# Will this change to a Trainium2 kernel pass its check?

The kernel runs 3 model parts in a row (gemma1b, dsv2, olmo1) on the 8 cores of one Trainium2 chip. It is written with Tile and Bass and kept as a source tree under src/, which a build step joins into one file. The check builds it, runs it in the instruction-level simulator with the race detector on, and compares the outputs with a reference. The source before the change passes.

## The change

~~~diff
--- a/src/common/exchange.py
+++ b/src/common/exchange.py
@@ -2,7 +2,7 @@
 from concourse.libnrt import get_dma_mask_from_physical, logical_to_physical_core_id, PhysicalAddress
 CHIP = [list(range(8))]
 class Round:
-    OPEN = 3
+    OPEN = 5
     def __init__(self, tc, into):
         self.tc, self.into, self.open = tc, into, []
     def __enter__(self):
--- a/src/dsv2/attn_out.py
+++ b/src/dsv2/attn_out.py
@@ -7,9 +7,9 @@
     a, z = (FIRST, OWN) if second else (0, FIRST)
     t = z - a
     parts, n = ((m.sums0, m.sums1), SPLIT) if second else ((m.sumsx,), TILES)
-    sq, out, root = (m.sqb, m.h2b, m.rsb) if second else (m.sqa, m.h2a, m.rsa)
-    banks, total = ((b[7], b[5]), b[6]) if second else ((b[0],), b[1])
-    uses = [*parts, m.x1, sq, root, out, m.y0a, c.ident, c.ones, c.gain, c.eps, total, *banks] + [m.hall2a, m.ha] * second
+    sq, outs, root = (m.sqb, (m.h2b0, m.h2b1), m.rsb) if second else (m.sqa, (m.h2a,), m.rsa)
+    banks, total = ((b[2], b[4]), b[5]) if second else ((b[0],), b[1])
+    uses = [*parts, m.x1, sq, root, *outs, m.y0a, c.ident, c.ones, c.gain, c.eps, total, *banks] + [m.hall2a, m.ha] * second
     with lanes.section("dsv2.attn_out", uses) as s:
         pe, act, dve = s.pe, s.act, s.dve
         s.warm()
@@ -28,8 +28,7 @@
             squared.append(act.up(norms.squares(nc, sq[:, tiles, :], m.x1[:, tiles, a:z])))
             nc.vector.wait_ge(dve.sem, x1)
             gains = norms.over_tokens(gain(c, "dsv2_g_m")[:, tiles], t)
-            sent = dve.up(nc.vector.tensor_tensor(out[:, tiles, :], m.x1[:, tiles, a:z], gains, ALU.mult))
-        s.free(dve, sent, out)
+            s.free(dve, dve.up(nc.vector.tensor_tensor(outs[i][:], m.x1[:, tiles, a:z], gains, ALU.mult)), outs[i])
         if second:
             s.free(dve, ffn_pack(nc, s, m), m.ha)
         for k in range(TILES):
--- a/src/dsv2/ffn.py
+++ b/src/dsv2/ffn.py
@@ -59,10 +59,9 @@
 def pack(nc, s, m):
     return s.dve.up(nc.vector.tensor_copy(m.ha[:].rearrange("p n (c t) -> p c n t", c=8), m.hall2a[:]))
 def pack_more(env, m):
-    for half, out in enumerate((m.hb0, m.hb1)):
-        with env.lanes.section("dsv2.pack_more", [m.hall2b, out]) as s:
-            tiles = slice(SPLIT * half, SPLIT * half + SPLIT)
-            s.dve.up(env.nc.vector.tensor_copy(out[:].rearrange("p n (c t) -> p c n t", c=8), m.hall2b[:, :, tiles, :]))
+    for arrived, out in ((m.hall2b0, m.hb0), (m.hall2b1, m.hb1)):
+        with env.lanes.section("dsv2.pack_more", [arrived, out]) as s:
+            s.dve.up(env.nc.vector.tensor_copy(out[:].rearrange("p n (c t) -> p c n t", c=8), arrived[:]))
 def lift_piece(env, m, first, last, split=0):
     nc, banks = env.nc, env.banks[:6] if split else env.banks[5 : 5 + min(3, last - first)]
     with env.lanes.section("dsv2.lift", [m.hb0, m.hb1, m.gate0, m.gate1, m.up0, m.up1, m.rootsb, m.act, m.hidb, *banks]) as s:
--- a/src/dsv2/plan.py
+++ b/src/dsv2/plan.py
@@ -46,13 +46,15 @@
     "sums1": (A + 27712, [128, 8, 8, 26], BF16),
     "x1": (A + 32480, [128, 16, 32], F32),
     "h2a": (A + 16352, [128, 16, 6], BF16),
-    "h2b": (A + 16544, [128, 16, 26], BF16),
+    "h2b0": (A + 16544, [128, 8, 26], BF16),
+    "h2b1": (A + 16960, [128, 8, 26], BF16),
     "rsa": (A + 13280, [128, 6], F32),
     "rsb": (A + 13312, [128, 26], F32),
     "rootsa": (CONST + 6112, [128, 8, 6], F32),
     "rootsb": (CONST + 2592, [128, 8, 26], F32),
     "hall2a": (A + 3328, [128, 8, 16, 6], BF16),
-    "hall2b": (A + 4864, [128, 8, 16, 26], BF16),
+    "hall2b0": (A + 4864, [128, 8, 8, 26], BF16),
+    "hall2b1": (A + 8192, [128, 8, 8, 26], BF16),
     "ha": (A + 17504, [128, 16, 48], BF16),
     "hb0": (A + 37088, [128, 8, 208], BF16),
     "hb1": (A + 40416, [128, 8, 208], BF16),
--- a/src/gemma1b/plan.py
+++ b/src/gemma1b/plan.py
@@ -65,7 +65,7 @@
     "partb": (A, [128, 8, 9, 16], BF16),
     "sumsa0": (A + 20544, [128, 8, 5, 32], BF16),
     "sumsa1": (A + 23104, [128, 8, 4, 32], BF16),
-    "sumsb": (A + 49792, [128, 8, 9, 16], BF16),
+    "sumsb": (W + 140800, [128, 8, 9, 16], BF16),
     "fold": (A + 11520, [128, 9, 32], F32),
     "fsq": (A + 12672, [128, 9, 32], BF16),
     "nat": (A + 20736, [128, 1152], BF16),
--- a/src/schedule.py
+++ b/src/schedule.py
@@ -112,7 +112,6 @@
         stream.gate()
         stream.batch(lifts[0])
         g_ffn.lift_waiting(env, g, 0, 1, 2)
-        warm.section(env, env.banks[7], 4)
         g_fold.start(env, g, 0)
         g_fold.start(env, g, 1)
         g_fold.finish(env, g, False, d.y0a)
@@ -140,7 +139,8 @@
     d_scores.run(env, d, g_ffn.lower_waiting(env, g))
 def dsv2_out(env, d, g, o):
     stream = env.stream
-    with Round(env.tc, [d.sumsx[:], d.sums0[:], d.sums1[:], d.hall2a[:], d.hall2b[:], g.sumsb[:], d.rootsa[:], d.rootsb[:]]) as r:
+    into = [d.sumsx[:], d.sums0[:], d.sums1[:], d.hall2a[:], d.hall2b0[:], d.hall2b1[:], d.rootsa[:], d.rootsb[:], g.sumsb[:]]
+    with Round(env.tc, into) as r:
         d_mix.start(env, d)
         r.scatter(0, d.partx[:])
         d_mix.products(env, d, 0)
@@ -150,12 +150,13 @@
         d_attn_out.run(env, d, False)
         r.gather(3, d.h2a[:])
         r.gather(6, d.rsa[:], "R p t -> S p R t")
+        d_attn_out.run(env, d, True)
+        r.gather(4, d.h2b0[:])
+        r.gather(5, d.h2b1[:])
+        r.gather(7, d.rsb[:], "R p t -> S p R t")
+        stream.sent(env.lanes)
         g_ffn.leave_lower(env, g)
-        r.scatter(5, g.partb[:])
-        d_attn_out.run(env, d, True)
-        r.gather(4, d.h2b[:])
-        r.gather(7, d.rsb[:], "R p t -> S p R t")
-        stream.sent(env.lanes)
+        r.scatter(8, g.partb[:])
         env.nc.scalar.preload_act_table_set(SILU)
         d_ffn.lift(env, d)
 def dsv2_ffn(env, d, g, o):
@@ -164,16 +165,10 @@
     stream.batch(*d_layer.lower_loads(env, d))
     more = o_layer.loads(env, o)
     stream.run((more["k"][:2], more["k"][2:]))
-    env.nc.scalar.preload_act_table_set(LOG_EXP)
-    warm.section(env, env.banks[7], 6)
-    g_fold.start(env, g)
     d_ffn.pack_more(env, d)
-    g_fold.finish(env, g, True, env.c.y0t)
-    env.nc.scalar.preload_act_table_set(SILU)
-    warm.section(env, env.banks[6], 4)
     d_ffn.lift_piece(env, d, 0, 3, split=SPLIT)
     d_ffn.lower(env, d)
-    g_output.rows(env, g)
+    g_fold.start(env, g)
 def settle(env, *last):
     env.nc.sync.clobber_nop([env.nc.sync.lower_ap(t[:]) for t in last])
 def tail(env, g, d, o, outs):
@@ -186,8 +181,6 @@
         env.stream.gate()
         more = o_layer.loads(env, o)
         env.stream.run((more["qkv"][:1], more["qkv"][1:]))
-        g_output.own(env, g, y0)
-        r.to_rank0(6, g.nat[:48, :], g_output.place(y0))
         d_ffn.lift_piece(env, d, 3, 6)
         nc.scalar.preload_act_table_set(LOG_EXP)
         d_fold.first(env, d)
@@ -200,8 +193,12 @@
         env.stream.run((more["v"][:2], more["v"][2:], more["wo"]))
         r.scatter(5, d.y1t[:, :, 0:6].rearrange("p (s n) t -> p s n t", s=8))
         o_scores.prepare(env, o)
+        g_fold.finish(env, g, True, env.c.y0t)
         for chunk in range(4):
             o_cache.run(env, o, chunk)
+        g_output.rows(env, g)
+        g_output.own(env, g, y0)
+        r.to_rank0(6, g.nat[:48, :], g_output.place(y0))
         d_ffn.lower_piece(env, d, 0, 4)
         o_token.run(env, o)
         d_ffn.lower_piece(env, d, 4, 9)
@@ -219,10 +216,10 @@
         r.to_rank0(7, d.nat0[:32, :], g_output.place(y1[0]))
         on_rank0(tc, lambda: d_output.store(env, y1, 0, outs[1]))
         d_fold.second(env, d, 1)
+        o_output.project(env, o)
+        r.to_rank0(9, o.y[:48, :], o_output.place(o.rows))
         d_output.rows(env, d, 1, outs[1], g_output.place)
         r.to_rank0(8, d.nat1[:32, :], g_output.place(y1[1]))
-        o_output.project(env, o)
-        r.to_rank0(9, o.y[:48, :], o_output.place(o.rows))
         o_output.store_own(env, o, outs[2])
         settle(env, d.sumsa, d.down, o.hall, o.mix, d.nat0, d.sumsb0, d.sumsb1, o.pt, o.p, o.new, o.st, o.s, o.hp, o.t, o.inv, o.vt, o.qr, o.prod,
                d.hidb, d.partb0, d.partb1, o.k0, o.k1, o.k2, o.k3, o.v0, o.v1, o.v2, o.v3, o.wq, o.wk, o.wv, *env.banks[:6])
~~~

## Review

What order do the last parts of the schedule give from dsv2_out on, where the gemma1b fold, rows and the sends move?

~~~text
$ cat -n src/schedule.py | sed -n '138,217p'
138	        d_keys.run(env, d)
139	    env.nc.gpsimd.tensor_copy(env.c.y0t[:, :, :OWN], d.y0a[:])
140	    d_scores.run(env, d, g_ffn.lower_waiting(env, g))
141	def dsv2_out(env, d, g, o):
142	    stream = env.stream
143	    with Round(env.tc, [d.sumsx[:], d.sums0[:], d.sums1[:], d.hall2a[:], d.hall2b[:], g.sumsb[:], d.rootsa[:], d.rootsb[:]]) as r:
144	        d_mix.start(env, d)
145	        r.scatter(0, d.partx[:])
146	        d_mix.products(env, d, 0)
147	        r.scatter(1, d.part0[:])
148	        d_mix.products(env, d, 1)
149	        r.scatter(2, d.part1[:])
150	        d_attn_out.run(env, d, False)
151	        r.gather(3, d.h2a[:])
152	        r.gather(6, d.rsa[:], "R p t -> S p R t")
153	        g_ffn.leave_lower(env, g)
154	        r.scatter(5, g.partb[:])
155	        d_attn_out.run(env, d, True)
156	        r.gather(4, d.h2b[:])
157	        r.gather(7, d.rsb[:], "R p t -> S p R t")
158	        stream.sent(env.lanes)
159	        env.nc.scalar.preload_act_table_set(SILU)
160	        d_ffn.lift(env, d)
161	def dsv2_ffn(env, d, g, o):
162	    stream = env.stream
163	    stream.gate()
164	    stream.batch(*d_layer.lower_loads(env, d))
165	    more = o_layer.loads(env, o)
166	    stream.run((more["k"][:2], more["k"][2:]))
167	    env.nc.scalar.preload_act_table_set(LOG_EXP)
168	    warm.section(env, env.banks[7], 6)
169	    g_fold.start(env, g)
170	    d_ffn.pack_more(env, d)
171	    g_fold.finish(env, g, True, env.c.y0t)
172	    env.nc.scalar.preload_act_table_set(SILU)
173	    warm.section(env, env.banks[6], 4)
174	    d_ffn.lift_piece(env, d, 0, 3, split=SPLIT)
175	    d_ffn.lower(env, d)
176	    g_output.rows(env, g)
177	def settle(env, *last):
178	    env.nc.sync.clobber_nop([env.nc.sync.lower_ap(t[:]) for t in last])
179	def tail(env, g, d, o, outs):
180	    nc, tc = env.nc, env.tc
181	    y0, y1 = g_output.buffer(env), d_output.buffers(env)
182	    into = [d.sumsa[:], o.hall[:], o.mixall[:], d.sumsb0[:], d.sumsb1[:], o.res[:], y0[:], y1[0][:], y1[1][:], o.rows[:], o.roots[:]]
183	    with Round(tc, into) as r:
184	        r.scatter(0, d.parta[:])
185	        env.stream.sent(env.lanes)
186	        env.stream.gate()
187	        more = o_layer.loads(env, o)
188	        env.stream.run((more["qkv"][:1], more["qkv"][1:]))
189	        g_output.own(env, g, y0)
190	        r.to_rank0(6, g.nat[:48, :], g_output.place(y0))
191	        d_ffn.lift_piece(env, d, 3, 6)
192	        nc.scalar.preload_act_table_set(LOG_EXP)
193	        d_fold.first(env, d)
194	        o_entry.start(env, o, d.y1t)
195	        r.gather(1, o.h[:])
196	        o_entry.finish(env, o)
197	        r.gather(10, o.rs[:], "R p t -> S p R t")
198	        env.stream.sent(env.lanes)
199	        env.stream.gate()
200	        env.stream.run((more["v"][:2], more["v"][2:], more["wo"]))
201	        r.scatter(5, d.y1t[:, :, 0:6].rearrange("p (s n) t -> p s n t", s=8))
202	        o_scores.prepare(env, o)
203	        for chunk in range(4):
204	            o_cache.run(env, o, chunk)
205	        d_ffn.lower_piece(env, d, 0, 4)
206	        o_token.run(env, o)
207	        d_ffn.lower_piece(env, d, 4, 9)
208	        r.scatter(3, d.partb0[:])
209	        d_ffn.lower_piece(env, d, 9, 14, o_scores.products(env, o, each=4))
210	        o_scores.weights(env, o)
211	        d_ffn.lower_piece(env, d, 14, 16)
212	        r.scatter(4, d.partb1[:])
213	        o_scores.flip(env, o)
214	        o_mix.run(env, o)
215	        r.gather(2, o.mix[:])
216	        on_rank0(tc, lambda: g_output.store(env, y0, outs[0], after=r.last_send()))
217	        d_fold.second(env, d, 0)
~~~

The schedule lines do not place memory. Where does the dsv2 plan put the tiles near h2b, hall2b and their neighbours?

~~~text
$ cat -n src/dsv2/plan.py | sed -n '1,80p'
1	from src.common.arena import BF16, CONST, F32, WEIGHT as W, WORK as A
2	TABLE = {
3	    "wkv": (W + 69312, [128, 16, 576], BF16),
4	    "wq": (W + 87744, [128, 16, 384], BF16),
5	    "wqr": (W + 100032, [128, 9, 128], BF16),
6	    "lift": (W + 104128, [128, 4, 512], BF16),
7	    "wo": (W + 108224, [128, 2, 2048], BF16),
8	    "gate0": (W + 116480, [128, 5568], BF16),
9	    "gate1": (W + 127616, [128, 5568], BF16),
10	    "up0": (W, [128, 5568], BF16),
11	    "up1": (W + 11136, [128, 5568], BF16),
12	    "down": (W + 22272, [128, 6, 2048], BF16),
13	    "wtmp": (A + 39712, [128, 2, 384], F32),
14	    "y0a": (CONST + 5536, [128, 9, 32], BF16),
15	    "yall": (W + 138752, [128, 8, 9, 32], BF16),
16	    "sqall": (W + 143360, [128, 9, 256], BF16),
17	    "rsq": (A + 53952, [128, 2], F32),
18	    "yg": (A + 25152, [128, 16, 32], BF16),
19	    "sq": (A + 15328, [128, 9, 32], BF16),
20	    "sqa": (A + 15328, [128, 16, 6], BF16),
21	    "sqb": (A + 15520, [128, 16, 26], BF16),
22	    "lv": (A + 13280, [128, 4, 256], BF16),
23	    "rs": (A + 17376, [128, 32], F32),
24	    "lat": (A + 17504, [128, 5, 32], BF16),
25	    "latg": (A + 17824, [128, 4, 32], F32),
26	    "lsq": (A + 18336, [128, 4, 32], BF16),
27	    "lrs": (A + 18592, [128, 32], F32),
28	    "mixa": (A + 18720, [128, 2, 48], BF16),
29	    "mixb": (A + 18912, [128, 2, 208], BF16),
30	    "latall": (A + 29920, [128, 8, 5, 32], BF16),
31	    "q": (A + 32480, [128, 3, 256], BF16),
32	    "kn": (A + 34016, [128, 2, 256], BF16),
33	    "kr": (A + 16352, [128, 2, 256], BF16),
34	    "v": (A + 36064, [128, 2, 256], BF16),
35	    "t": (A + 47008, [128, 2, 256], F32),
36	    "kt": (A + 20736, [128, 2, 256], F32),
37	    "sm": (W + 146944, [128, 4, 256], F32),
38	    "st": (A + 53888, [128, 16], F32),
39	    "p": (W + 138752, [128, 4, 256], BF16),
40	    "pt": (W + 144896, [128, 2, 2, 256], BF16),
41	    "partx": (A + 37088, [128, 8, 16, 6], BF16),
42	    "part0": (A + 38624, [128, 8, 8, 26], BF16),
43	    "part1": (A + 41952, [128, 8, 8, 26], BF16),
44	    "sumsx": (A + 22848, [128, 8, 16, 6], BF16),
45	    "sums0": (A + 24384, [128, 8, 8, 26], BF16),
46	    "sums1": (A + 27712, [128, 8, 8, 26], BF16),
47	    "x1": (A + 32480, [128, 16, 32], F32),
48	    "h2a": (A + 16352, [128, 16, 6], BF16),
49	    "h2b": (A + 16544, [128, 16, 26], BF16),
50	    "rsa": (A + 13280, [128, 6], F32),
51	    "rsb": (A + 13312, [128, 26], F32),
52	    "rootsa": (CONST + 6112, [128, 8, 6], F32),
53	    "rootsb": (CONST + 2592, [128, 8, 26], F32),
54	    "hall2a": (A + 3328, [128, 8, 16, 6], BF16),
55	    "hall2b": (A + 4864, [128, 8, 16, 26], BF16),
56	    "ha": (A + 17504, [128, 16, 48], BF16),
57	    "hb0": (A + 37088, [128, 8, 208], BF16),
58	    "hb1": (A + 40416, [128, 8, 208], BF16),
59	    "act": (A + 34560, [128, 3, 208], F32),
60	    "hida": (A + 19744, [128, 6, 48], BF16),
61	    "hidb": (A, [128, 6, 208], BF16),
62	    "parta": (A + 23232, [128, 8, 16, 6], BF16),
63	    "sumsa": (A + 24768, [128, 8, 16, 6], BF16),
64	    "partb0": (A + 37920, [128, 8, 8, 26], BF16),
65	    "partb1": (A + 41248, [128, 8, 8, 26], BF16),
66	    "sumsb0": (A + 44576, [128, 8, 8, 26], BF16),
67	    "sumsb1": (A + 47904, [128, 8, 8, 26], BF16),
68	    "y1t": (A + 51232, [128, 16, 32], BF16),
69	    "nat0": (A + 23232, [128, 1024], BF16),
70	    "nat1": (A + 20736, [128, 1024], BF16),
71	}
~~~

Where does the gemma1b plan put sumsb, partb, fold and nat, and what lies near W + 140800?

~~~text
$ cat -n src/gemma1b/plan.py | sed -n '1,80p'
1	from src.common.arena import BF16, CONST, F32, WEIGHT as W, WORK as A
2	TABLE = {
3	    "wk0": (W, [128, 4, 256], BF16),
4	    "wk1": (W + 2048, [128, 5, 256], BF16),
5	    "wv": (W + 4608, [128, 9, 256], BF16),
6	    "wq": (W + 9216, [128, 9, 256], BF16),
7	    "wo": (W + 13824, [128, 2, 1152], BF16),
8	    "gate": (W + 22080, [128, 9, 864], BF16),
9	    "up0": (W + 37632, [128, 4, 864], BF16),
10	    "up1": (W + 44544, [128, 5, 864], BF16),
11	    "down": (W + 53184, [128, 7, 1152], BF16),
12	    "xo": (A, [128, 1152], BF16),
13	    "xt": (A + 2304, [128, 9, 48], F32),
14	    "sq": (A + 4032, [128, 9, 48], BF16),
15	    "xg": (A + 4896, [128, 9, 48], F32),
16	    "rs": (A + 49600, [128, 48], F32),
17	    "kprod": (A + 6624, [128, 4, 48], F32),
18	    "ksq": (A + 7392, [128, 2, 48], BF16),
19	    "krs": (A + 7584, [128, 48], F32),
20	    "kvo": (A + 7776, [128, 4, 48], BF16),
21	    "kvall": (A + 8160, [128, 8, 4, 48], BF16),
22	    "xgo": (A + 11232, [128, 9, 48], BF16),
23	    "xq": (W + 69312, [128, 2, 1152], BF16),
24	    "sqq": (W + 73920, [128, 9, 192], BF16),
25	    "xgq": (A + 20544, [128, 9, 192], BF16),
26	    "vt": (A + 47008, [128, 2, 384], BF16),
27	    "v": (A + 43168, [128, 3, 256], BF16),
28	    "qprod": (A + 15168, [128, 4, 192], F32),
29	    "qsq": (A + 18240, [128, 2, 192], BF16),
30	    "rq": (A + 19008, [128, 2], F32),
31	    "rs2": (A + 19072, [128, 48], F32),
32	    "pause": (W + 79744, [128, 1024], BF16),
33	    "qt": (A + 19776, [128, 2, 192], BF16),
34	    "sm": (A + 20544, [128, 2, 384], F32),
35	    "p": (A + 23616, [128, 2, 384], BF16),
36	    "qraw": (A + 25920, [128, 2, 192], F32),
37	    "kraw": (A + 27456, [128, 2, 48], F32),
38	    "pt": (A + 28224, [128, 3, 192], BF16),
39	    "st": (A + 29376, [128, 16], F32),
40	    "mix": (A + 29440, [128, 2, 192], BF16),
41	    "yhead0": (A + 15168, [128, 8, 5, 24], BF16),
42	    "yhead1": (A + 17088, [128, 8, 4, 24], BF16),
43	    "ysums0": (A + 49792, [128, 8, 5, 24], BF16),
44	    "ysums1": (A + 51712, [128, 8, 4, 24], BF16),
45	    "t": (A + 30208, [128, 9, 48], F32),
46	    "h2": (A + 31936, [128, 9, 32], BF16),
47	    "h2c": (A + 32512, [128, 9, 16], BF16),
48	    "x1": (A + 45280, [128, 9, 32], F32),
49	    "x1b": (CONST + 1920, [128, 9, 16], F32),
50	    "hall": (A + 32800, [128, 8, 9, 32], BF16),
51	    "hallc": (A + 37408, [128, 8, 9, 16], BF16),
52	    "roots": (A + 13280, [128, 8, 32], F32),
53	    "rootsc": (A + 14304, [128, 8, 16], F32),
54	    "eps2": (CONST + 2496, [128, 48], BF16),
55	    "root": (A + 14816, [128, 32], F32),
56	    "rootc": (A + 14944, [128, 16], F32),
57	    "xtg": (A + 20544, [128, 9, 48], F32),
58	    "ygg": (A + 22272, [128, 9, 48], F32),
59	    "gg": (A + 24000, [128, 9], F32),
60	    "act": (A, [128, 3, 256], F32),
61	    "hida": (A + 3072, [128, 7, 256], BF16),
62	    "hidb": (A + 52096, [128, 7, 128], BF16),
63	    "parta0": (A + 6912, [128, 8, 5, 32], BF16),
64	    "parta1": (A + 9472, [128, 8, 4, 32], BF16),
65	    "partb": (A, [128, 8, 9, 16], BF16),
66	    "sumsa0": (A + 20544, [128, 8, 5, 32], BF16),
67	    "sumsa1": (A + 23104, [128, 8, 4, 32], BF16),
68	    "sumsb": (A + 49792, [128, 8, 9, 16], BF16),
69	    "fold": (A + 11520, [128, 9, 32], F32),
70	    "fsq": (A + 12672, [128, 9, 32], BF16),
71	    "nat": (A + 20736, [128, 1152], BF16),
72	}
~~~

The diff places sumsb, 2304 bytes long, at W + 140800; fold keeps A + 11520. The plans read so far show the gemma1b and dsv2 tiles only; the olmo plan has not been seen. Which source files exist, so that the remaining tables and sections can be opened?

~~~text
$ wc -l src/*
     1 src/NAME
   206 src/build.py
    22 src/common/arena.py
    37 src/common/consts.py
    11 src/common/env.py
    50 src/common/exchange.py
   134 src/common/ffn.py
    17 src/common/leave.py
    17 src/common/norms.py
   108 src/common/order.py
   123 src/common/setup.py
    25 src/common/softmax.py
    48 src/common/stream.py
    14 src/common/tables.py
     9 src/common/warm.py
    41 src/dsv2/attn_out.py
     9 src/dsv2/config.py
    77 src/dsv2/ffn.py
    16 src/dsv2/fold.py
    37 src/dsv2/keys.py
    49 src/dsv2/latent.py
    39 src/dsv2/layer.py
    42 src/dsv2/mix.py
    14 src/dsv2/output.py
    71 src/dsv2/plan.py
    44 src/dsv2/queries.py
    31 src/dsv2/scores.py
    50 src/gemma1b/attn_out.py
    12 src/gemma1b/config.py
    51 src/gemma1b/entry.py
    57 src/gemma1b/ffn.py
    37 src/gemma1b/fold.py
    29 src/gemma1b/heads.py
    42 src/gemma1b/keys.py
    14 src/gemma1b/layer.py
    20 src/gemma1b/mix.py
    19 src/gemma1b/output.py
    72 src/gemma1b/plan.py
    27 src/gemma1b/queries.py
    30 src/gemma1b/scores.py
    17 src/main.py
    25 src/olmo1/cache.py
    10 src/olmo1/config.py
    25 src/olmo1/entry.py
    13 src/olmo1/layer.py
    27 src/olmo1/mix.py
    25 src/olmo1/output.py
    37 src/olmo1/plan.py
    61 src/olmo1/scores.py
    34 src/olmo1/token.py
   230 src/schedule.py
  2256 total
~~~

Both plans import offsets from the arena module. How does the arena allocate overlapping tiles, and what happens to a tile when another one is taken over its bytes?

~~~text
$ cat -n src/common/arena.py | sed -n '1,80p'
1	from types import SimpleNamespace
2	from concourse import mybir
3	BF16, F32 = mybir.dt.bfloat16, mybir.dt.float32
4	CONST, WORK, WEIGHT, END = 0, 7616, 61696, 212800
5	class Arena:
6	    def __init__(self, nc, stack):
7	        self.nc = nc
8	        self.base = -(-nc.sbuf_base // 64) * 64
9	        self.slab = stack.enter_context(nc.sbuf_tensor("arena", [128, END // 4], F32, align_bytes=64))
10	        assert nc.sbuf_base - self.base >= END, (nc.sbuf_base, self.base)
11	        self.banks = [stack.enter_context(nc.psum_tensor(f"bank{i}", [128, 512], F32)) for i in range(8)]
12	    def lay(self, prefix, table):
13	        out = {}
14	        for name, (at, shape, dtype) in table.items():
15	            size = 2 if dtype == BF16 else 4
16	            for n in shape[1:]:
17	                size *= n
18	            assert at % 32 == 0 and at + size <= END, (prefix, name, at, size)
19	            out[name] = self.nc.alloc_sbuf_tensor_at(f"{prefix}_{name}", shape, dtype, offset=self.base + at)
20	        return SimpleNamespace(**out)
21	def half(bank):
22	    return bank[:, :].bitcast(BF16)
~~~

The arena lays every tile at a fixed address over one slab with no release, so overlaps are legal to it and order must come from elsewhere. The olmo table sits in src/olmo1/plan.py, which the listing shows. Which olmo tiles lie over fold, fsq, nat, rs and sumsb of gemma1b?

~~~text
$ cat -n src/olmo1/plan.py | sed -n '1,37p'
1	from src.common.arena import BF16, CONST, F32, WEIGHT as W, WORK as A
2	TABLE = {
3	    **{f"k{i}": (W + 71424 + 6144 * i, [128, 24, 128], BF16) for i in range(4)},
4	    **{f"v{i}": (W + 46848 + 6144 * i, [128, 24, 128], BF16) for i in range(4)},
5	    "wq": (W + 96000, [128, 16, 256], BF16),
6	    "wk": (W + 104192, [128, 16, 256], BF16),
7	    "wv": (W + 138752, [128, 16, 256], BF16),
8	    "wo0": (W + 112384, [128, 8, 256], BF16),
9	    "wo1": (W + 146944, [128, 8, 256], BF16),
10	    "mean": (A + 3264, [128, 6], F32),
11	    "cen": (A + 2496, [128, 16, 6], F32),
12	    "sq": (A + 20320, [128, 16, 6], BF16),
13	    "rs": (A + 20704, [128, 6], F32),
14	    "roots": (CONST + 6304, [128, 8, 6], F32),
15	    "h": (A + 20512, [128, 16, 6], BF16),
16	    "hall": (A + 13280, [128, 8, 16, 6], BF16),
17	    "hp": (A + 17504, [128, 16, 48], BF16),
18	    "qk": (A + 14816, [128, 192], BF16),
19	    "turned": (A + 15200, [128, 192], F32),
20	    "qr": (A + 15968, [128, 192], BF16),
21	    "vt": (A + 16352, [128, 96], F32),
22	    "prod": (A + 16736, [128, 96], F32),
23	    "s": (A + 17120, [128, 96], F32),
24	    "st": (A + 17504, [128, 16], F32),
25	    "p": (A + 17568, [128, 128], BF16),
26	    "inv": (A + 17824, [128, 96], F32),
27	    "ps": (A + 11520, [128, 128], BF16),
28	    "pt": (A + 11776, [128, 2, 96], BF16),
29	    "new": (A + 18528, [128, 128], F32),
30	    "t": (A + 19040, [128, 96], F32),
31	    "mix": (A + 19424, [128, 2, 48], BF16),
32	    "mixall": (A + 52256, [128, 8, 2, 48], BF16),
33	    "res": (A + 30400, [128, 8, 2, 6], BF16),
34	    "yt": (A + 30592, [128, 96], BF16),
35	    "rows": (A + 7424, [128, 1792], BF16),
36	    "y": (A + 31296, [128, 256], BF16),
37	}
~~~

The changed schedule splits the gemma1b fold of the second part into start and finish at distant places. What tiles and banks does each half use, and does anything live across the two?

~~~text
$ cat -n src/gemma1b/fold.py | sed -n '1,37p'
1	from src.common import ffn, norms
2	from src.common.consts import ALU, gain
3	from src.gemma1b.config import FIRST, OWN, SPLIT, TILES
4	PARTS = ((0, SPLIT), (SPLIT, TILES))
5	def _view(m, second):
6	    a, z = (FIRST, OWN) if second else (0, FIRST)
7	    return z - a, m.fsq[:, :, : z - a], m.fold[:, :, : z - a]
8	def start(env, m, part=None):
9	    nc, c, second = env.nc, env.c, part is None
10	    t, sq, yg = _view(m, second)
11	    (a, z), sums, bank = ((0, TILES), m.sumsb, env.banks[7]) if second else (PARTS[part], (m.sumsa0, m.sumsa1)[part], env.banks[7 - part])
12	    with env.lanes.section("gemma.fold", [sums, m.fold, m.fsq, c.ident, c.gain, bank]) as s:
13	        s.warm()
14	        full = ffn.fold(nc, s.pe, c.ident, bank[:, : (z - a) * t], lambda r: sums[:, r, :, :])
15	        y = bank[:, : (z - a) * t].rearrange("p (n t) -> p n t", n=z - a)
16	        nc.scalar.wait_ge(s.pe.sem, full)
17	        got = s.act.up(norms.squares(nc, sq[:, a:z, :], y))
18	        s.free(s.act, got, m.fsq)
19	        nc.vector.wait_ge(s.act.sem, got)
20	        s.dve.up(nc.vector.tensor_tensor(yg[:, a:z, :], y, norms.over_tokens(gain(c, "gemma1b_g_m2")[:, a:z], t), ALU.mult))
21	def finish(env, m, second, out):
22	    nc, c, bank = env.nc, env.c, env.banks[6 if second else 5]
23	    t, sq, yg = _view(m, second)
24	    x1 = m.x1b if second else m.x1
25	    eps2 = m.eps2[:, FIRST:] if second else m.eps2[:, :FIRST]
26	    with env.lanes.section("gemma.folded", [m.fold, m.fsq, m.rs2, m.eps2, x1, out, c.ident, c.ones, bank]) as s:
27	        s.warm()
28	        nc.tensor.matmul(bank[:, :t], c.ident[:, :], eps2, start=True, stop=False)
29	        for k in range(TILES):
30	            last = nc.tensor.matmul(bank[:, :t], c.ones[:, :], sq[:, k, :], start=False, stop=k == TILES - 1)
31	        root = norms.root(nc, s, m.rs2[:, :t], bank[:, :t], 0.0, (s.pe, s.pe.up(last)))
32	        nc.vector.wait_ge(s.act.sem, root)
33	        scaled = s.dve.up(nc.vector.tensor_tensor(yg, yg, norms.over_tiles(m.rs2[:, :t], TILES), ALU.mult))
34	        nc.vector.wait_ge(s.dve.sem, scaled)
35	        dst = out[:, :, FIRST:] if out is c.y0t else out[:]
36	        s.free(s.dve, s.dve.up(nc.vector.tensor_tensor(dst, yg, x1[:], ALU.add)), out)
37	        s.tick(s.dve)
~~~

The schedule keeps the waiting gemma1b lower pieces and leave_lower before the partb scatter. Which banks and tiles do these hold, and can they meet the new banks 2, 4 and 5 of attn_out?

~~~text
$ cat -n src/gemma1b/ffn.py | sed -n '1,57p'
1	from src.common import ffn
2	from src.common.consts import ACT
3	from src.gemma1b.config import FIRST, HIDDEN_TILES, LATE, OWN, SPLIT, TILES
4	TILES_ROWS = [(i, rows) for i, (_, rows) in enumerate(HIDDEN_TILES)]
5	AT = [at for at, _ in HIDDEN_TILES]
6	ROWS = [rows for _, rows in HIDDEN_TILES]
7	MORE = 8 * (OWN - FIRST)
8	WAIT = {0: (0, 1), 1: (2, 3), 2: (4, 5), 4: (6,)}
9	LOWER_WAIT = (6, 7)
10	def _weights(m):
11	    gate = lambda i, k: m.gate[:, k, AT[i] : AT[i] + ROWS[i]]
12	    return gate, lambda i, k: m.up0[:, k, AT[i] : AT[i] + ROWS[i]] if k < LATE else m.up1[:, k - LATE, AT[i] : AT[i] + ROWS[i]]
13	def _lift(nc, s, m, banks, tiles, hid, moving, columns, root):
14	    return ffn.lift(
15	        nc, s, banks, tiles, TILES, *_weights(m), moving,
16	        ACT.Gelu_apprx_tanh, lambda i: m.act[:, i, :], lambda i: hid[: ROWS[i], i, :], columns, root=root,
17	    )
18	def _down(m):
19	    return lambda n, k: m.down[: ROWS[k], k, 128 * n : 128 * n + 128]
20	def _lower(nc, s, m, banks, outs, hid, out, ready, columns, halves=None, between=None):
21	    ffn.lower(
22	        nc, s, banks, outs, len(ROWS), _down(m),
23	        lambda k: hid[: ROWS[k], k, :], ready,
24	        out, columns, lambda bank: bank.rearrange("p (c t) -> p c t", c=8), halves, between,
25	    )
26	def first(env, m, more, late):
27	    nc, b = env.nc, env.banks
28	    uses = [m.hall, m.roots, m.gate, m.up0, m.up1, m.down, m.act, m.hida, m.parta0, m.parta1, *b[:7]]
29	    uses += {id(t): t for t in more}.values()
30	    with env.lanes.section("gemma.ffn", uses) as s:
31	        s.warm()
32	        ready = _lift(nc, s, m, b[0:3], TILES_ROWS, m.hida, lambda k: m.hall[:, :, k, :], 8 * FIRST, m.roots[:])
33	        out = ffn.in_halves(SPLIT, m.parta0, m.parta1)
34	        _lower(nc, s, m, b[3:7], range(TILES), m.hida, out, ready, 8 * FIRST, (SPLIT, m.parta0, m.parta1), lambda i: late(s, i))
35	def lift_waiting(env, m, *tiles):
36	    place = {i: (env.banks[b], 2 * MORE * j) for b, group in WAIT.items() for j, i in enumerate(group)}
37	    banks = {id(place[i][0]): place[i][0] for i in tiles}.values()
38	    with env.lanes.section("gemma.lift", [m.hallc, m.gate, m.up0, m.up1, *banks]) as s:
39	        ffn.lift_waiting(env.nc, s, tiles, TILES, *_weights(m), lambda k: m.hallc[:, :, k, :], place.get, MORE)
40	def leave_waiting(env, m):
41	    groups = [(env.banks[b], tiles, ROWS[tiles[-1]]) for b, tiles in WAIT.items()]
42	    with env.lanes.section("gemma.leave", [m.act, m.hidb, m.rootsc, *(bank for bank, _, _ in groups)]) as s:
43	        ffn.leave_waiting(env.nc, s, groups, MORE, ACT.Gelu_apprx_tanh, m.act, lambda tiles: m.hidb[:, tiles[0] : tiles[-1] + 1, :], m.rootsc[:])
44	def lower_waiting(env, m):
45	    banks = [env.banks[i] for i in LOWER_WAIT]
46	    work = lambda s: ffn.lower_waiting(env.nc, s, range(len(banks) * 4), len(ROWS), _down(m), lambda k: m.hidb[: ROWS[k], k, :], lambda n: (banks[n // 4], MORE * (n % 4)), MORE)
47	    return (m.hidb, m.down, *banks), work
48	def leave_lower(env, m):
49	    nc, banks = env.nc, [env.banks[i] for i in LOWER_WAIT]
50	    first = 4 * len(banks)
51	    with env.lanes.section("gemma.leave", [m.hidb, m.down, m.partb, *banks, env.banks[3]]) as s:
52	        wide = lambda bank, n: bank[:, : MORE * n].rearrange("p (n c t) -> p c n t", n=n, c=8)
53	        s.act.up(nc.scalar.copy(m.partb[:, :, 0:4, :], wide(banks[0], 4)))
54	        s.dve.up(nc.vector.tensor_copy(m.partb[:, :, 4:8, :], wide(banks[1], 4)))
55	        last = ffn.lower_waiting(nc, s, range(first, TILES), len(ROWS), _down(m), lambda k: m.hidb[: ROWS[k], k, :], lambda n: (env.banks[3], MORE * (n - first)), MORE)
56	        nc.scalar.wait_ge(s.pe.sem, last)
57	        s.act.up(nc.scalar.copy(m.partb[:, :, first:, :], wide(env.banks[3], TILES - first)))
~~~

Banks 6 and 7 carry gemma1b sums until leave_lower lines 51 to 57, and attn_out would now take 2, 4 and 5. fold.finish of the second part takes bank 6. The olmo plan places t at A + 19040 over gemma1b rs2 at A + 19072, and ps over fold. Which of these and which banks does olmo scores hold across the moved fold finish and rows?

~~~text
$ cat -n src/olmo1/scores.py | sed -n '1,61p'
1	from concourse import mybir
2	from src.common.arena import half
3	from src.common.consts import ACT, ALU
4	from src.olmo1.config import CHUNK, HALF, PAIRS, SCALE, SEQS, cached
5	def products(env, m, each=3):
6	    nc, c, b = env.nc, env.c, env.banks
7	    keys = (m.k0, m.k1, m.k2, m.k3)
8	    def steps(s):
9	        for _ in range(12):
10	            yield
11	        nc.tensor.matmul(b[3][:PAIRS, 0:1], m.prod[:, :], c.ones32[:, :], start=True, stop=True)
12	        for pair in range(PAIRS):
13	            chunk, at = divmod(cached(pair), CHUNK)
14	            last = nc.tensor.matmul(b[0][:, pair : pair + 1], keys[chunk][:, at, :], m.qr[:, pair : pair + 1], start=True, stop=True)
15	            if pair % each == each - 1 and pair < PAIRS - 1:
16	                yield
17	        nc.vector.wait_ge(s.pe.sem, s.pe.up(last))
18	        copied = s.dve.up(nc.vector.tensor_copy(m.s[:], b[0][:, :PAIRS]))
19	        for _ in range(5):
20	            yield
21	        nc.tensor.wait_ge(s.dve.sem, copied)
22	        done = s.pe.up(nc.tensor.transpose(b[1][:PAIRS, :128], m.s[:, :], c.ident32[:, :]))
23	        s.free(s.pe, done, b[1], b[3])
24	    return (*keys, m.qr, m.s, m.prod, c.ident32, c.ones32, b[0], b[1], b[3]), steps
25	def weights(env, m):
26	    nc, b = env.nc, env.banks
27	    with env.lanes.section("olmo.weights", [m.st, m.p, m.ps, m.new, b[1], b[3]]) as s:
28	        act, dve = s.act, s.dve
29	        st = lambda i: m.st[:PAIRS, i : i + 1]
30	        a = dve.up(nc.vector.reduce_max(st(0), b[1][:PAIRS, :128], axis=mybir.AxisListType.X))
31	        nc.vector.wait_ge(dve.sem, a)
32	        a = dve.up(nc.vector.tensor_tensor(st(1), st(0), b[3][:PAIRS, 0:1], ALU.max))
33	        nc.vector.wait_ge(dve.sem, a)
34	        a = dve.up(nc.vector.tensor_scalar(st(2), st(1), -SCALE, None, ALU.mult))
35	        nc.scalar.wait_ge(dve.sem, a)
36	        act.up(nc.scalar.activation(m.p[:PAIRS, :], b[1][:PAIRS, :128], ACT.Exp, bias=st(2), scale=SCALE))
37	        e = act.up(nc.scalar.activation(st(3), b[3][:PAIRS, 0:1], ACT.Exp, bias=st(2), scale=SCALE))
38	        nc.vector.wait_ge(act.sem, e)
39	        dve.up(nc.vector.tensor_copy(m.ps[:PAIRS, HALF:], m.p[:PAIRS, :HALF]))
40	        dve.up(nc.vector.tensor_copy(m.ps[:PAIRS, :HALF], m.p[:PAIRS, HALF:]))
41	        dve.up(nc.vector.tensor_copy(m.new[:PAIRS, :], st(3).to_broadcast([PAIRS, 128])))
42	def prepare(env, m):
43	    env.nc.gpsimd.memset(m.pt[:], 0.0)
44	def flip(env, m):
45	    nc, c, b = env.nc, env.c, env.banks
46	    with env.lanes.section("olmo.flip", [m.p, m.ps, m.pt, m.new, c.ident, c.ident32, c.ones, b[2], b[4], b[6]]) as s:
47	        pe, act, dve = s.pe, s.act, s.dve
48	        flipped = pe.up(nc.tensor.transpose(half(b[2])[:, :PAIRS], m.p[:PAIRS, :], c.ident[:PAIRS, :PAIRS]))
49	        flopped = pe.up(nc.tensor.transpose(half(b[6])[:, :PAIRS], m.ps[:PAIRS, :], c.ident[:PAIRS, :PAIRS]))
50	        nc.tensor.matmul(b[4][:, :PAIRS], m.new[:PAIRS, :], c.ident32[:PAIRS, :PAIRS], start=True, stop=True)
51	        nc.vector.wait_ge(pe.sem, flipped)
52	        nc.scalar.wait_ge(pe.sem, flopped)
53	        for h in range(2):
54	            rows, cols = slice(64 * h, 64 * h + 64), slice(SEQS * h, SEQS * h + SEQS)
55	            plain = dve.up(nc.vector.tensor_copy(m.pt[rows, h, cols], half(b[2])[rows, cols]))
56	            other = act.up(nc.scalar.copy(m.pt[rows, 1 - h, cols], half(b[6])[rows, cols]))
57	        nc.tensor.wait_ge(dve.sem, plain)
58	        nc.tensor.wait_ge(act.sem, other)
59	        for j in range(2):
60	            last = nc.tensor.matmul(b[4][:, 128 : 128 + PAIRS], c.ones[:, :], m.pt[:, j, :], start=j == 0, stop=j == 1)
61	        pe.up(last)
~~~

Olmo prepare memsets pt, A + 11776 to 12160, inside fold, A + 11520 to 12672, before fold.finish reads fold. How do Tile and the simulator name and police a raw tensor whose bytes a different raw tensor has since written?

~~~text
$ grep -rnE 'raw (sbuf )?tensor|belongs to|now holds|alloc_sbuf_tensor_at|bytes .*(taken|reused)|other tensor|bad read' lib/concourse
(library or docs, not printed)
~~~

The grep pointed to bass_interp_rust.pyi line 462 on reads of another tensor's bytes. What exactly makes that check raise?

~~~text
$ cat -n lib/concourse/bass_interp_rust.pyi | sed -n '440,500p'
(library or docs, not printed)
~~~

The simulator stub, bass_interp_rust.pyi lines 461 to 463, describes a check that is enabled unless a run does not test its data values: with it on, reading unwritten bytes, or bytes that another tensor wrote last, raises. The fold bytes under olmo pt are the hazard that decides. Does the run stop at fold.finish?

## Verdict

1. The change delays gemma1b fold.finish into the tail, moves sumsb and the attn_out banks, and splits h2b and hall2b.
2. Banks: attn_out takes 2, 4 and 5, while 6 and 7 hold gemma1b sums until leave_lower (gemma1b/ffn.py 51 to 54). No clash.
3. Split tiles: h2b0 ends at A + 16544 + 416 = 16960, where h2b1 starts; hall2b0 ends at A + 4864 + 3328 = 8192, where hall2b1 starts. Closed.
4. sumsb, W + 140800 to 143104, lies in olmo wv, W + 138752 to 146944. The wv load follows fold.start in program order. Its wait was not read: open, likely covered.
5. Deciding hazard: fold is A + 11520 to 12672 and olmo pt is A + 11776 to 12160. Before, start and finish both ran in dsv2_ffn, ahead of o_scores.prepare. Now start runs at the end of dsv2_ffn, prepare memsets the whole of pt (olmo1/scores.py 43), and finish comes directly after it. Tiles 2 to 4 of fold start at bytes 256, 384 and 512, inside pt at bytes 256 to 640.
6. finish reads fold at gemma1b/fold.py 33. Those bytes were last written through pt. Waits cannot restore them, and with its check on, as it is by default, the simulator raises on another tensor's bytes. Without that check y0 would be wrong.

Forecast: bad read.

## The check

~~~text
tile_stack_gemma1b_dsv2_olmo1.py: 49 modules, 2097 lines
E   concourse.bass_interp.WorkerFailure: Worker process crashed during simulation: 1 (exit code 1), 2 (exit code 1), 3 (exit code 1), 4 (exit code 1), 5 (exit code 1), 6 (exit code 1), 7 (exit code 1), 8 (exit code 1)
E   Worker 1 raised RuntimeError: Attempt to read data for sbuf tensor timed_kernel/gemma_fold_177 (id: 90) accessed memory that's potentially conflicting with
E     - timed_kernel/olmo_pt_281 (debug: Some(OpDebugInfo(OpDebugInfoData { op_name: None, tensorizer_id: None, filename: Some("tile_stack_gemma1b_dsv2_olmo1.py"), lineno: Some(22), bass_funcname: Some("common_arena__Arena.lay"), kernel_name: Some("test_tile_stack_gemma1b_dsv2_olmo1:timed_kernel"), 
E    [len(self.mem_ids) = 215]
E   caused by RuntimeError: in instruction I-2970: OpDebugInfo(OpDebugInfoData { op_name: None, tensorizer_id: None, filename: Some("tile_stack_gemma1b_dsv2_olmo1.py"), lineno: Some(87), bass_funcname: Some("common_order__Engine.__getattr__.<locals>.call"), kernel_name: Some("test_tile_stack_gemma1b_dsv2_olmo1:timed_kernel"), 
E   (The other workers' errors are in this exception's `raised`, and on stderr.)
1 failed
~~~

## Finding the cause

Yes, the run stopped at the read of gemma_fold bytes that olmo_pt had written. fold.finish also reads x1b, CONST + 1920 to 2496, and eps2, CONST + 2496 to 2592, now later. Do constant tiles lie over these?

~~~text
$ cat -n src/common/consts.py | sed -n '1,37p'
1	import math
2	from concourse import mybir
3	from src.common.arena import BF16, CONST, F32
4	ALU, ACT = mybir.AluOpType, mybir.ActivationFunctionType
5	FAR = -1e30
6	D1, D2 = math.sqrt(1152.0), math.sqrt(2048.0)
7	GAINS = {
8	    "gemma1b_g_a": (0, 9, 1.0, 1.0), "gemma1b_g_a2": (9, 9, 1.0, D1), "gemma1b_g_m": (18, 9, 1.0, D1), "gemma1b_g_m2": (27, 9, 1.0, D1),
9	    "gemma1b_g_kn": (36, 2, 0.0, 16.0), "gemma1b_g_qn": (38, 2, 0.0, 1.0),
10	    "dsv2_g_a": (40, 16, 0.0, 1.0), "dsv2_g_m": (56, 16, 0.0, D2), "dsv2_g_c": (72, 4, 0.0, math.sqrt(512.0)), "olmo1_g_a": (76, 16, 0.0, D2),
11	}
12	LATER = 40
13	ROWS = 94
14	TABLE = {
15	    "ident": (CONST, [128, 128], BF16),
16	    "ones": (CONST + 256, [128, 128], BF16),
17	    "ident32": (CONST + 512, [128, 128], F32),
18	    "turn32": (CONST + 1024, [128, 128], BF16),
19	    "turn64": (CONST + 1280, [128, 128], BF16),
20	    "gain": (CONST + 1536, [128, ROWS], F32),
21	    "mask1": (CONST + 1920, [128, 2, 384], BF16),
22	    "mask2": (CONST + 3456, [128, 2, 256], BF16),
23	    "cos2": (CONST + 4480, [128, 256], BF16),
24	    "sin2": (CONST + 4992, [128, 256], BF16),
25	    "pos": (CONST + 5504, [128, 6], F32),
26	    "eps": (CONST + 7424, [128, 6], F32),
27	    "ones32": (CONST + 7456, [128, 1], F32),
28	    "weights2": (CONST + 7488, [128, 2], BF16),
29	    "cs1": (CONST + 5536, [128, 2, 48], BF16),
30	    "csq": (CONST + 5728, [128, 2, 192], BF16),
31	    "y0t": (CONST + 6528, [128, 9, 48], BF16),
32	}
33	EPS = [1152 * 1e-6, 256 * 1e-12, 2048 * 1e-6, 512 * 1e-12, 1e-6]
34	LOG_EXP, GELU, SILU = "natural_log_exp_and_others", "gelu_apprx_tanh_and_others", "silu_and_others"
35	def gain(c, name):
36	    first, rows, _, _ = GAINS[name]
37	    return c.gain[:, first : first + rows]
~~~

The source is now the changed one. In which exact lines do prepare and fold.finish stand in the tail, and what precedes the first use of pt in flip?

~~~text
$ cat -n src/schedule.py | sed -n '172,230p'
172	def settle(env, *last):
173	    env.nc.sync.clobber_nop([env.nc.sync.lower_ap(t[:]) for t in last])
174	def tail(env, g, d, o, outs):
175	    nc, tc = env.nc, env.tc
176	    y0, y1 = g_output.buffer(env), d_output.buffers(env)
177	    into = [d.sumsa[:], o.hall[:], o.mixall[:], d.sumsb0[:], d.sumsb1[:], o.res[:], y0[:], y1[0][:], y1[1][:], o.rows[:], o.roots[:]]
178	    with Round(tc, into) as r:
179	        r.scatter(0, d.parta[:])
180	        env.stream.sent(env.lanes)
181	        env.stream.gate()
182	        more = o_layer.loads(env, o)
183	        env.stream.run((more["qkv"][:1], more["qkv"][1:]))
184	        d_ffn.lift_piece(env, d, 3, 6)
185	        nc.scalar.preload_act_table_set(LOG_EXP)
186	        d_fold.first(env, d)
187	        o_entry.start(env, o, d.y1t)
188	        r.gather(1, o.h[:])
189	        o_entry.finish(env, o)
190	        r.gather(10, o.rs[:], "R p t -> S p R t")
191	        env.stream.sent(env.lanes)
192	        env.stream.gate()
193	        env.stream.run((more["v"][:2], more["v"][2:], more["wo"]))
194	        r.scatter(5, d.y1t[:, :, 0:6].rearrange("p (s n) t -> p s n t", s=8))
195	        o_scores.prepare(env, o)
196	        g_fold.finish(env, g, True, env.c.y0t)
197	        for chunk in range(4):
198	            o_cache.run(env, o, chunk)
199	        g_output.rows(env, g)
200	        g_output.own(env, g, y0)
201	        r.to_rank0(6, g.nat[:48, :], g_output.place(y0))
202	        d_ffn.lower_piece(env, d, 0, 4)
203	        o_token.run(env, o)
204	        d_ffn.lower_piece(env, d, 4, 9)
205	        r.scatter(3, d.partb0[:])
206	        d_ffn.lower_piece(env, d, 9, 14, o_scores.products(env, o, each=4))
207	        o_scores.weights(env, o)
208	        d_ffn.lower_piece(env, d, 14, 16)
209	        r.scatter(4, d.partb1[:])
210	        o_scores.flip(env, o)
211	        o_mix.run(env, o)
212	        r.gather(2, o.mix[:])
213	        on_rank0(tc, lambda: g_output.store(env, y0, outs[0], after=r.last_send()))
214	        d_fold.second(env, d, 0)
215	        d_output.rows(env, d, 0, outs[1], g_output.place)
216	        r.to_rank0(7, d.nat0[:32, :], g_output.place(y1[0]))
217	        on_rank0(tc, lambda: d_output.store(env, y1, 0, outs[1]))
218	        d_fold.second(env, d, 1)
219	        o_output.project(env, o)
220	        r.to_rank0(9, o.y[:48, :], o_output.place(o.rows))
221	        d_output.rows(env, d, 1, outs[1], g_output.place)
222	        r.to_rank0(8, d.nat1[:32, :], g_output.place(y1[1]))
223	        o_output.store_own(env, o, outs[2])
224	        settle(env, d.sumsa, d.down, o.hall, o.mix, d.nat0, d.sumsb0, d.sumsb1, o.pt, o.p, o.new, o.st, o.s, o.hp, o.t, o.inv, o.vt, o.qr, o.prod,
225	               d.hidb, d.partb0, d.partb1, o.k0, o.k1, o.k2, o.k3, o.v0, o.v1, o.v2, o.v3, o.wq, o.wk, o.wv, *env.banks[:6])
226	        on_rank0(tc, lambda: (d_output.store(env, y1, 1, outs[1]), o_output.store(env, o, outs[2])))
227	        settle(env, d.nat1, d.y1t, o.y, o.yt, o.mixall, o.res, o.wo0, o.wo1, *env.banks[6:])
~~~

The schedule would leave nat written after the cache chunks, near token work. Which tiles and banks does the olmo token step touch, and do they meet rs2, A + 19072, or nat, A + 20736?

~~~text
$ cat -n src/olmo1/token.py | sed -n '1,34p'
1	from src.common.ffn import times_root
2	from src.common.consts import ALU
3	from src.olmo1.config import HEADS, PAIRS, SEQS, TILES
4	def run(env, m):
5	    nc, lanes, c, b = env.nc, env.lanes, env.c, env.banks
6	    uses = [m.hall, m.hp, m.wq, m.wk, m.wv, m.qk, m.turned, m.qr, m.vt, m.prod, m.roots, c.turn64, c.gain, *b[:3]]
7	    with lanes.section("olmo.token", uses) as s:
8	        pe, act, dve = s.pe, s.act, s.dve
9	        nc.tensor.wait_ge(dve.sem, dve.up(nc.vector.tensor_copy(m.hp[:].rearrange("p n (c t) -> p c n t", c=8), m.hall[:])))
10	        for i, w in enumerate((m.wq, m.wk, m.wv)):
11	            bank = b[0] if i < 2 else b[1]
12	            for h in range(HEADS):
13	                at = PAIRS * (i % 2) + SEQS * h
14	                for k in range(TILES):
15	                    last = nc.tensor.matmul(bank[:, at : at + SEQS], w[:, k, 128 * h : 128 * h + 128], m.hp[:, k, :], start=k == 0, stop=k == TILES - 1)
16	            if i:
17	                full = pe.up(last)
18	            if i == 1:
19	                nc.scalar.wait_ge(pe.sem, full)
20	                qk = act.up(nc.scalar.copy(m.qk[:], b[0][:, : 2 * PAIRS]))
21	        nc.tensor.wait_ge(act.sem, qk)
22	        swapped = pe.up(nc.tensor.matmul(b[2][:, : 2 * PAIRS], c.turn64[:, :], m.qk[:, :], start=True, stop=True))
23	        groups = lambda ap: ap.rearrange("p (i c) -> p i c", c=SEQS)
24	        nc.vector.wait_ge(pe.sem, swapped)
25	        t = dve.up(nc.vector.tensor_scalar(m.turned[:], b[2][:, : 2 * PAIRS], c.gain[:, 93:94], None, ALU.mult))
26	        nc.vector.wait_ge(act.sem, qk)
27	        nc.vector.wait_ge(dve.sem, t)
28	        t = dve.up(nc.vector.scalar_tensor_tensor(m.turned[:], b[0][:, : 2 * PAIRS], c.gain[:, 92:93], m.turned[:], ALU.mult, ALU.add))
29	        nc.vector.wait_ge(dve.sem, t)
30	        t = dve.up(times_root(nc, groups(m.qr[:]), groups(m.turned[:]), m.roots[:]))
31	        nc.vector.wait_ge(dve.sem, t)
32	        dve.up(nc.vector.tensor_tensor(m.prod[:], m.qr[:, :PAIRS], m.qr[:, PAIRS:], ALU.mult))
33	        nc.vector.wait_ge(pe.sem, full)
34	        dve.up(times_root(nc, groups(m.vt[:]), groups(b[1][:, :PAIRS]), m.roots[:]))
~~~

Constant tiles give mask1 over x1b and eps2, but mask1 is a first-layer tile and token shows no write of rs2 or nat. Lines 195 and 196 show prepare directly before fold.finish, and flip first uses pt at line 210. Does exchanging the two lines let the kernel pass?

Worker 1 raised at a read of gemma_fold whose bytes olmo_pt had written. fold covers A + 11520 to 12672 and pt covers A + 11776 to 12160. g_fold.start writes fold at the end of dsv2_ffn. In tail, src/schedule.py line 195 then runs o_scores.prepare, which memsets pt, and line 196 runs g_fold.finish, which reads fold at src/gemma1b/fold.py line 33. Tiles 2, 3 and 4 of fold start at bytes 256, 384 and 512 of it, inside pt at bytes 256 to 640. The change set this off by moving the finish from dsv2_ffn to a place behind prepare. The values of pt are first needed in flip at line 210, so prepare can follow the finish.

~~~diff
--- a/src/schedule.py
+++ b/src/schedule.py
@@ -192,8 +192,8 @@
         env.stream.gate()
         env.stream.run((more["v"][:2], more["v"][2:], more["wo"]))
         r.scatter(5, d.y1t[:, :, 0:6].rearrange("p (s n) t -> p s n t", s=8))
+        g_fold.finish(env, g, True, env.c.y0t)
         o_scores.prepare(env, o)
-        g_fold.finish(env, g, True, env.c.y0t)
         for chunk in range(4):
             o_cache.run(env, o, chunk)
         g_output.rows(env, g)
~~~

The build should accept the new order, and the read of fold should find bytes written through fold. The memset of pt then waits for fold.finish and still comes before flip. The kernel likely passes; the wv load over sumsb and the longer open sends remain the less certain points.

~~~text
tile_stack_gemma1b_dsv2_olmo1.py: 49 modules, 2097 lines
Relative error of output 0 in the simulator: 5.162e-03
Relative error of output 1 in the simulator: 6.758e-03
Relative error of output 2 in the simulator: 7.625e-03
1 passed
~~~

The fix was run again with one part left out at a time (lines of the changed kernel):
- src/schedule.py:195: needed; without it: E   concourse.bass_interp.WorkerFailure: Worker process crashed during simulation: 1 (exit code 1), 2 (exit code 1), 3 (exit code 1), 4 (exit code 1), 5 (exit code 1), 6 (exit code 1), 7 (exit code 1)
- src/schedule.py:196: needed; without it: E   concourse.bass_interp.WorkerFailure: Worker process crashed during simulation: 1 (exit code 1), 2 (exit code 1), 3 (exit code 1), 4 (exit code 1), 5 (exit code 1), 6 (exit code 1), 7 (exit code 1)

## Why

In src/gemma1b/plan.py, fold covers A + 11520 to 12672; in src/olmo1/plan.py, pt covers A + 11776 to 12160, inside it. The change kept the g_fold.start of the second part in dsv2_ffn but moved its finish into tail, directly behind o_scores.prepare, whose memset writes all of pt. The finish then read fold bytes last written through pt, and the run stopped at a read of gemma_fold potentially conflicting with olmo_pt. Exchanging those two calls in src/schedule.py, with the rest of the change kept, made the kernel pass, which isolates their order as the cause.

In these runs the kernel failed with the pt memset between this start and finish of fold, and passed, before the change and after the fix, with the memset behind the finish.

Read before the verdict: src/schedule.py:138-217, src/dsv2/plan.py:1-80, src/gemma1b/plan.py:1-80, src/common/arena.py:1-80, src/olmo1/plan.py:1-37, src/gemma1b/fold.py:1-37, src/gemma1b/ffn.py:1-57, src/olmo1/scores.py:1-61, lib/concourse/bass_interp_rust.pyi:440-500.
